# Will this change to a Trainium2 kernel pass its check?

The kernel runs 3 model parts in a row (tinystar, lstm, stablelm) on the 8 cores of one Trainium2 chip. It is written with Tile and Bass and kept as a source tree under src/, which a build step joins into one file. The check builds it, runs it in the instruction-level simulator with the race detector on, and compares the outputs with a reference. The source before the change passes.

## The change

~~~diff
--- a/src/tinystar/attend.py
+++ b/src/tinystar/attend.py
@@ -5,12 +5,13 @@
 from src.tinystar.config import E, GROUPS, JT, PER, ROWS, upper
 FIRST = {3: 0, 2: 6, 1: 2, 0: 0}
 LATER = {3: 0, 1: 2, 2: 0, 0: 2}
+UNITS = ((6, 7), (4, 5), (3,), (2,), (1,), (0,))
 class Attend:
     def __init__(self, s, arena, c, p, l):
         self.s, self.nc, self.arena, self.c, self.p, self.l = s, s.lanes.nc, arena, c, p, l
         self.scored, self.topped, self.based, self.turned, self.weighed, self.mixed = ({} for _ in range(6))
         self.divided, self.back = {}, {}
-        self.tiles = []
+        self.units = []
         self.readers = {}
     def claim(self, *banks):
         for bank in banks:
@@ -62,37 +63,42 @@
         n = moves.copy_after(s, s.act, p.qt[E:E + 1, g, cols], ps[:, cols], (s.pe, s.pe.mark(last)))
         self.based.update({(g, m): n for m in tiles})
         self.readers[3] = (s.act, n)
-    def turn(self, g, j):
-        s, nc, p, first = self.s, self.nc, self.p, j // 2
-        bank = 4 + len(self.tiles) % 2
-        self.tiles.append((g, j))
+    def turn(self, g, unit):
+        s, nc, p, first = self.s, self.nc, self.p, unit[0] // 2
+        bank, width = 4 + len(self.units) % 2, 512 - first * P
+        self.units.append((g, unit))
         self.claim(bank)
         s.pe.wait(s.act, max(self.keyed, *(self.based[g, m] for m in range(first, 4))))
-        ps = self.arena.bank(bank)[:, 0:512 - first * P]
-        nc.tensor.matmul(ps, lhsT=p.kt[:, j, :], rhs=p.qt[:, g, first * P:], start=True, stop=False)
-        self.turned[g, j] = s.pe.mark(nc.tensor.matmul(ps[:, 0:P], lhsT=self.c.ident[:], rhs=p.maskt[:, j % 2, :], start=False, stop=True))
-    def weigh(self, g, j):
-        s, p, n = self.s, self.p, self.tiles.index((g, j))
-        bank, cols = 4 + n % 2, 512 - j // 2 * P
-        s.act.wait(s.pe, self.turned[g, j])
+        ps = self.arena.bank(bank)[:, 0:len(unit) * width].rearrange("p (j n) -> p j n", n=width)
+        for i, j in enumerate(unit):
+            nc.tensor.matmul(ps[:, i], lhsT=p.kt[:, j, :], rhs=p.qt[:, g, first * P:], start=i == 0, stop=False, skip_group_check=True)
+        mask = p.maskt[:, unit[0] % 2:unit[0] % 2 + len(unit), :]
+        last = nc.tensor.matmul(ps[:, :, 0:P], lhsT=self.c.ident[:], rhs=mask, start=False, stop=True, skip_group_check=True)
+        self.turned[g, unit] = s.pe.mark(last)
+    def weigh(self, g, unit):
+        s, p, n = self.s, self.p, self.units.index((g, unit))
+        bank, cols = 4 + n % 2, len(unit) * (512 - unit[0] // 2 * P)
+        s.act.wait(s.pe, self.turned[g, unit])
         if n >= 4:
-            s.act.wait(s.pe, self.mixed[self.tiles[n - 4]])
-        self.weighed[g, j] = s.act.mark(self.nc.scalar.activation(p.pt[n % 4][:, 0:cols], self.arena.bank(bank)[:, 0:cols], Act.Exp))
-        self.readers[bank] = (s.act, self.weighed[g, j])
-    def mix(self, g, j):
-        s, nc, p, n = self.s, self.nc, self.p, self.tiles.index((g, j))
-        bank, first, weights = 6 + g % 2, j // 2, p.pt[n % 4]
-        s.pe.wait(s.act, max(self.weighed[g, j], self.valued))
-        if j == JT - 1:
+            s.act.wait(s.pe, self.mixed[self.units[n - 4]])
+        self.weighed[g, unit] = s.act.mark(self.nc.scalar.activation(p.pt[n % 4][:, 0:cols], self.arena.bank(bank)[:, 0:cols], Act.Exp))
+        self.readers[bank] = (s.act, self.weighed[g, unit])
+    def mix(self, g, unit):
+        s, nc, p, n = self.s, self.nc, self.p, self.units.index((g, unit))
+        bank, first, new = 6 + g % 2, unit[0] // 2, unit == UNITS[0]
+        s.pe.wait(s.act, max(self.weighed[g, unit], self.valued))
+        if new:
             self.claim(bank)
-        for m in range(first, 4):
-            last = nc.tensor.matmul(self.arena.bank(bank)[:, m * P:m * P + E + 1], lhsT=weights[:, (m - first) * P:(m - first + 1) * P],
-                                    rhs=p.vt[:, j, 0:E + 1], start=j == JT - 1, stop=j == 0 and m == 3, skip_group_check=True)
-        self.mixed[g, j] = s.pe.mark(last)
+        for i, j in enumerate(unit):
+            for m in range(first, 4):
+                at = (i * (4 - first) + m - first) * P
+                last = nc.tensor.matmul(self.arena.bank(bank)[:, m * P:m * P + E + 1], lhsT=p.pt[n % 4][:, at:at + P], rhs=p.vt[:, j, 0:E + 1],
+                                        start=new and i == 0, stop=j == 0 and m == 3, skip_group_check=True)
+        self.mixed[g, unit] = s.pe.mark(last)
     def divide(self, g):
         s, nc, p = self.s, self.nc, self.p
         ps = self.arena.bank(6 + g % 2).rearrange("p (m n) -> p m n", n=P)
-        s.dve.wait(s.pe, self.mixed[g, 0])
+        s.dve.wait(s.pe, self.mixed[g, UNITS[-1]])
         s.dve.mark(nc.vector.reciprocal(p.inv[:], ps[:, :, E]))
         s.dve.wait_self()
         if g:
@@ -129,26 +135,30 @@
         a.keys()
         a.score(0, 2)
         a.top(0, 2)
+        warm(s, arena, 4, c.ident[:], p.qt[:, 0, :], 2)
         a.base(0, [3])
-        a.values()
         both = lambda g, m: (lambda: a.score(g, m), lambda: a.top(g, m))
-        behind = {(0, 7): both(0, 1), (0, 6): (lambda: a.base(0, [2]), *both(0, 0)), (0, 5): (lambda: a.base(0, [1]),),
-                  (0, 4): both(1, 3), (0, 3): (lambda: a.base(0, [0]), *both(1, 1)), (0, 2): both(1, 2), (0, 1): both(1, 0),
-                  (0, 0): (lambda: a.base(1, range(4)),),
-                  (1, 6): (lambda: a.settle(0), *both(2, 3)), (1, 5): both(2, 1), (1, 4): both(2, 2), (1, 3): both(2, 0),
-                  (1, 1): (lambda: a.base(2, range(4)),), (2, 6): (lambda: a.settle(1),)}
+        base = lambda g, *tiles: (lambda: a.base(g, tiles),)
+        behind = {
+            (0, 0): (a.values, *both(0, 1)), (0, 1): both(0, 0), (0, 2): both(1, 3),
+            (0, 3): (*both(1, 1), *base(1, 3)), (0, 4): both(1, 2), (0, 5): (*both(1, 0), *base(1, 0, 1, 2)),
+            (1, 0): both(2, 3), (1, 1): (lambda: a.settle(0), *both(2, 1)), (1, 2): (*base(2, 3), *both(2, 2)), (1, 3): both(2, 0),
+            (1, 5): base(2, 0, 1, 2), (2, 1): (lambda: a.settle(1),)}
+        before = {(0, 1): base(0, 2), (0, 2): base(0, 1), (0, 4): base(0, 0)}
         last = None
         for g in range(GROUPS):
-            for j in reversed(range(JT)):
-                a.turn(g, j)
-                a.weigh(g, j)
-                for do in behind.get((g, j), ()):
+            for u, unit in enumerate(UNITS):
+                for do in before.get((g, u), ()):
+                    do()
+                a.turn(g, unit)
+                a.weigh(g, unit)
+                for do in behind.get((g, u), ()):
                     do()
                 if last:
                     a.mix(*last)
-                if g and j == JT - 1:
+                if g and u == 0:
                     a.divide(g - 1)
-                last = (g, j)
+                last = (g, unit)
         a.mix(*last)
         a.divide(GROUPS - 1)
         warm(s, arena, 0, c.ident[:], p.qt[:, 0, :], 3)
~~~

## Review

The change groups the key tiles of attention into units and moves the steps of the pipeline. What does the unchanged src/tinystar/attend.py set for banks, readers, waits and the order of the steps?

~~~text
$ cat -n src/tinystar/attend.py | sed -n '1,80p'
1	from src.common import moves
2	from src.common.order import Section
3	from src.common.types import P, Act, Alu, Axis
4	from src.common.warm import warm
5	from src.tinystar.config import E, GROUPS, JT, PER, ROWS, upper
6	FIRST = {3: 0, 2: 6, 1: 2, 0: 0}
7	LATER = {3: 0, 1: 2, 2: 0, 0: 2}
8	class Attend:
9	    def __init__(self, s, arena, c, p, l):
10	        self.s, self.nc, self.arena, self.c, self.p, self.l = s, s.lanes.nc, arena, c, p, l
11	        self.scored, self.topped, self.based, self.turned, self.weighed, self.mixed = ({} for _ in range(6))
12	        self.divided, self.back = {}, {}
13	        self.tiles = []
14	        self.readers = {}
15	    def claim(self, *banks):
16	        for bank in banks:
17	            if bank in self.readers:
18	                self.s.pe.wait(*self.readers[bank])
19	    def keys(self):
20	        s, p, kvall = self.s, self.p, self.p.kvall[self.l]
21	        for lane, t, rows in ((s.act, p.kt, slice(0, E)), (s.dve, p.vrow, slice(E, P))):
22	            for j in (4, 0):
23	                src = kvall[rows].rearrange("p r (j i) -> p j r i", i=16)[:, j:j + 4]
24	                n = moves.copy(s, lane, t[rows, j:j + 4, :].rearrange("p j (r i) -> p j r i", i=16), src)
25	            s.done(lane, t, kvall)
26	        self.keyed, self.rowed = s.act.n, n
27	    def values(self):
28	        s, p, high, ps = self.s, self.p, slice(E, P), self.arena.bank16(5)
29	        s.pe.wait(s.dve, self.rowed)
30	        n = moves.turn(s, self.c, ps, [p.vrow[high, j, :] for j in range(JT)], high)
31	        self.valued = moves.copy_after(s, s.act, p.vt[:, :, 0:E], ps[:, 0:JT * E].rearrange("p (j e) -> p j e", e=E), (s.pe, n))
32	        self.readers[5] = (s.act, self.valued)
33	    def score(self, g, m):
34	        s, nc, p = self.s, self.nc, self.p
35	        bank = (LATER if g else FIRST)[m]
36	        self.claim(bank, *([bank + 1] if m > 1 else []))
37	        lhs = p.qt[:, g, m * P:(m + 1) * P]
38	        keys = p.kvall[self.l][:].rearrange("p r (j i) -> p j r i", i=16)
39	        nj = 2 * m + 2
40	        for b in range(0, nj, 4):
41	            tiles, last = min(4, nj - b), b + 4 >= nj
42	            out = self.arena.bank(bank + b // 4)
43	            nc.tensor.matmul(out[:, 0:tiles * P], lhsT=lhs, rhs=keys[:, b:b + tiles], start=True, stop=not last)
44	        self.scored[g, m] = s.pe.mark(nc.tensor.matmul(out[:, (tiles - 2) * P:tiles * P], lhsT=self.c.ident[:], rhs=p.mask[:], start=False, stop=True))
45	    def top(self, g, m):
46	        s, bank = self.s, (LATER if g else FIRST)[m]
47	        s.dve.wait(s.pe, self.scored[g, m])
48	        ps = self.arena.bank(bank, 2 if m > 1 else 1)
49	        col = self.p.top[:, 4 * g + m:4 * g + m + 1]
50	        n = self.topped[g, m] = s.dve.mark(self.nc.vector.reduce_max(col, ps[:, 0:(2 * m + 2) * P], axis=Axis.X, negate=True))
51	        for b in range(bank, bank + (2 if m > 1 else 1)):
52	            self.readers[b] = (s.dve, n)
53	    def base(self, g, tiles):
54	        s, nc, p = self.s, self.nc, self.p
55	        cols = slice(tiles[0] * P, (tiles[-1] + 1) * P)
56	        ps = self.arena.bank(3)[E:E + 1, :]
57	        self.claim(3)
58	        s.pe.wait(s.dve, max(self.topped[g, m] for m in tiles))
59	        for m in tiles:
60	            last = nc.tensor.matmul(ps[:, m * P:(m + 1) * P], lhsT=p.top[:, 4 * g + m:4 * g + m + 1], rhs=self.c.ident[:], start=m == tiles[0],
61	                                    stop=m == tiles[-1], skip_group_check=True)
62	        n = moves.copy_after(s, s.act, p.qt[E:E + 1, g, cols], ps[:, cols], (s.pe, s.pe.mark(last)))
63	        self.based.update({(g, m): n for m in tiles})
64	        self.readers[3] = (s.act, n)
65	    def turn(self, g, j):
66	        s, nc, p, first = self.s, self.nc, self.p, j // 2
67	        bank = 4 + len(self.tiles) % 2
68	        self.tiles.append((g, j))
69	        self.claim(bank)
70	        s.pe.wait(s.act, max(self.keyed, *(self.based[g, m] for m in range(first, 4))))
71	        ps = self.arena.bank(bank)[:, 0:512 - first * P]
72	        nc.tensor.matmul(ps, lhsT=p.kt[:, j, :], rhs=p.qt[:, g, first * P:], start=True, stop=False)
73	        self.turned[g, j] = s.pe.mark(nc.tensor.matmul(ps[:, 0:P], lhsT=self.c.ident[:], rhs=p.maskt[:, j % 2, :], start=False, stop=True))
74	    def weigh(self, g, j):
75	        s, p, n = self.s, self.p, self.tiles.index((g, j))
76	        bank, cols = 4 + n % 2, 512 - j // 2 * P
77	        s.act.wait(s.pe, self.turned[g, j])
78	        if n >= 4:
79	            s.act.wait(s.pe, self.mixed[self.tiles[n - 4]])
80	        self.weighed[g, j] = s.act.mark(self.nc.scalar.activation(p.pt[n % 4][:, 0:cols], self.arena.bank(bank)[:, 0:cols], Act.Exp))
~~~

The second half of the change rewrites the schedule of the attention steps. What do the remaining lines of src/tinystar/attend.py hold for divide, settle and the order of the schedule?

~~~text
$ cat -n src/tinystar/attend.py | sed -n '81,160p'
81	        self.readers[bank] = (s.act, self.weighed[g, j])
82	    def mix(self, g, j):
83	        s, nc, p, n = self.s, self.nc, self.p, self.tiles.index((g, j))
84	        bank, first, weights = 6 + g % 2, j // 2, p.pt[n % 4]
85	        s.pe.wait(s.act, max(self.weighed[g, j], self.valued))
86	        if j == JT - 1:
87	            self.claim(bank)
88	        for m in range(first, 4):
89	            last = nc.tensor.matmul(self.arena.bank(bank)[:, m * P:m * P + E + 1], lhsT=weights[:, (m - first) * P:(m - first + 1) * P],
90	                                    rhs=p.vt[:, j, 0:E + 1], start=j == JT - 1, stop=j == 0 and m == 3, skip_group_check=True)
91	        self.mixed[g, j] = s.pe.mark(last)
92	    def divide(self, g):
93	        s, nc, p = self.s, self.nc, self.p
94	        ps = self.arena.bank(6 + g % 2).rearrange("p (m n) -> p m n", n=P)
95	        s.dve.wait(s.pe, self.mixed[g, 0])
96	        s.dve.mark(nc.vector.reciprocal(p.inv[:], ps[:, :, E]))
97	        s.dve.wait_self()
98	        if g:
99	            s.dve.wait(s.pe, self.back[g - 1])
100	        self.divided[g] = s.dve.mark(nc.vector.tensor_tensor(p.quotient[:], ps[:, :, 0:E], p.inv[:].unsqueeze(2).to_broadcast([P, 4, E]), Alu.mult))
101	        self.readers[6 + g % 2] = (s.dve, self.divided[g])
102	    def settle(self, g):
103	        s, nc, p = self.s, self.nc, self.p
104	        ps = self.arena.bank16(3)[0:E, 0:4 * P]
105	        out, ident = ps.rearrange("p (h m i) -> p m h i", h=PER, i=ROWS), self.c.ident[:].rearrange("p (h i) -> p h i", i=ROWS)
106	        self.claim(3)
107	        s.pe.wait(s.dve, self.divided[g])
108	        for m in range(4):
109	            last = nc.tensor.transpose(out[:, m], p.quotient[:, m, :], ident)
110	        self.back[g] = s.pe.mark(last)
111	        heads = [upper(4 * g + h) for h in range(PER)]
112	        for u in sorted({u for u, _ in heads}):
113	            h0, n = [u for u, _ in heads].index(u), sum(v == u for v, _ in heads)
114	            k = heads[h0][1]
115	            src = ps[:, h0 * P:(h0 + n) * P].rearrange("p (h i) -> p h i", i=P)
116	            self.readers[3] = (s.dve, moves.copy_after(s, s.dve, p.mix[u * E:(u + 1) * E, k:k + n, :], src, (s.pe, self.back[g])))
117	    def finish(self):
118	        s, p, (b01, b23, b45, b67) = self.s, self.p, self.arena.pairs
119	        s.done(s.pe, p.qt, p.kt, p.kvall[self.l], p.vrow, p.vt, p.top, p.mask, p.maskt, p.quotient, self.c.ident, *p.pt, b01, b23, b45, b67)
120	        s.done(s.act, p.vt, p.qt, *p.pt, b23, b45)
121	        s.done(s.dve, p.mix, p.top, p.inv, p.quotient, b01, b23, b67)
122	def run(lanes, arena, c, p, l, stream, loads):
123	    with Section(lanes, f"attend{l}") as s:
124	        a = Attend(s, arena, c, p, l)
125	        a.score(0, 3)
126	        s.sp.wait(s.pe, a.scored[0, 3])
127	        stream.pump(s, loads)
128	        a.top(0, 3)
129	        a.keys()
130	        a.score(0, 2)
131	        a.top(0, 2)
132	        a.base(0, [3])
133	        a.values()
134	        both = lambda g, m: (lambda: a.score(g, m), lambda: a.top(g, m))
135	        behind = {(0, 7): both(0, 1), (0, 6): (lambda: a.base(0, [2]), *both(0, 0)), (0, 5): (lambda: a.base(0, [1]),),
136	                  (0, 4): both(1, 3), (0, 3): (lambda: a.base(0, [0]), *both(1, 1)), (0, 2): both(1, 2), (0, 1): both(1, 0),
137	                  (0, 0): (lambda: a.base(1, range(4)),),
138	                  (1, 6): (lambda: a.settle(0), *both(2, 3)), (1, 5): both(2, 1), (1, 4): both(2, 2), (1, 3): both(2, 0),
139	                  (1, 1): (lambda: a.base(2, range(4)),), (2, 6): (lambda: a.settle(1),)}
140	        last = None
141	        for g in range(GROUPS):
142	            for j in reversed(range(JT)):
143	                a.turn(g, j)
144	                a.weigh(g, j)
145	                for do in behind.get((g, j), ()):
146	                    do()
147	                if last:
148	                    a.mix(*last)
149	                if g and j == JT - 1:
150	                    a.divide(g - 1)
151	                last = (g, j)
152	        a.mix(*last)
153	        a.divide(GROUPS - 1)
154	        warm(s, arena, 0, c.ident[:], p.qt[:, 0, :], 3)
155	        a.settle(GROUPS - 1)
156	        a.finish()
~~~

The places of the tiles the change touches are unknown. Which lines of src/ name the tiles pt, maskt, kt, vt, inv and the helper warm?

~~~text
$ grep -rnE '\b(pt|maskt|kt|vt|inv)\b|def warm|warm\(' src
src/tinystar/start.py:12:    nc.gpsimd.memset(p.kt[E:P, :, :], 1.0)
src/tinystar/start.py:13:    nc.gpsimd.memset(p.vt[:, :, E:], 1.0)
src/tinystar/start.py:22:    moves.copy_after(s, s.act, p.maskt[:].rearrange("p j n -> p (j n)"), ps, (s.pe, n))
src/tinystar/start.py:24:    s.done(s.act, p.maskt, arena.pairs[3])
src/tinystar/plan.py:16:        self.kt = act.take("ts_kt", [P, JT, P], BF16)
src/tinystar/plan.py:19:        self.vt = act.take("ts_vt", [P, JT, E + 2], BF16)
src/tinystar/plan.py:24:        self.pt = [act.take(f"ts_pt{i}", [P, 512], BF16) for i in range(4)]
src/tinystar/plan.py:25:        self.inv = act.take("ts_inv", [P, 4], F32)
src/tinystar/plan.py:33:        self.maskt = late.take("ts_maskt", [P, 2, P], BF16)
src/tinystar/ffn.py:50:        warm(s, arena, 0, c.ident[:], w_o[:, 0, 0:512], 0 if l else 7)
src/tinystar/attend.py:21:        for lane, t, rows in ((s.act, p.kt, slice(0, E)), (s.dve, p.vrow, slice(E, P))):
src/tinystar/attend.py:31:        self.valued = moves.copy_after(s, s.act, p.vt[:, :, 0:E], ps[:, 0:JT * E].rearrange("p (j e) -> p j e", e=E), (s.pe, n))
src/tinystar/attend.py:72:        nc.tensor.matmul(ps, lhsT=p.kt[:, j, :], rhs=p.qt[:, g, first * P:], start=True, stop=False)
src/tinystar/attend.py:73:        self.turned[g, j] = s.pe.mark(nc.tensor.matmul(ps[:, 0:P], lhsT=self.c.ident[:], rhs=p.maskt[:, j % 2, :], start=False, stop=True))
src/tinystar/attend.py:80:        self.weighed[g, j] = s.act.mark(self.nc.scalar.activation(p.pt[n % 4][:, 0:cols], self.arena.bank(bank)[:, 0:cols], Act.Exp))
src/tinystar/attend.py:84:        bank, first, weights = 6 + g % 2, j // 2, p.pt[n % 4]
src/tinystar/attend.py:90:                                    rhs=p.vt[:, j, 0:E + 1], start=j == JT - 1, stop=j == 0 and m == 3, skip_group_check=True)
src/tinystar/attend.py:96:        s.dve.mark(nc.vector.reciprocal(p.inv[:], ps[:, :, E]))
src/tinystar/attend.py:100:        self.divided[g] = s.dve.mark(nc.vector.tensor_tensor(p.quotient[:], ps[:, :, 0:E], p.inv[:].unsqueeze(2).to_broadcast([P, 4, E]), Alu.mult))
src/tinystar/attend.py:119:        s.done(s.pe, p.qt, p.kt, p.kvall[self.l], p.vrow, p.vt, p.top, p.mask, p.maskt, p.quotient, self.c.ident, *p.pt, b01, b23, b45, b67)
src/tinystar/attend.py:120:        s.done(s.act, p.vt, p.qt, *p.pt, b23, b45)
src/tinystar/attend.py:121:        s.done(s.dve, p.mix, p.top, p.inv, p.quotient, b01, b23, b67)
src/tinystar/attend.py:154:        warm(s, arena, 0, c.ident[:], p.qt[:, 0, :], 3)
src/common/warm.py:1:def warm(s, arena, bank, lhs, rhs, n):
~~~

The lines of src/tinystar/attend.py show claim waiting on readers of this section, while warm is set in src/common/warm.py. Hazards named: bank 4 written by warm before the first Attend.claim of it, qt read by warm before base writes row E, and start=False on a fresh part of a bank. Does warm wait for anything?

~~~text
$ cat -n src/common/warm.py | sed -n '1,30p'
1	def warm(s, arena, bank, lhs, rhs, n):
2	    s.claim(s.pe, bank)
3	    for _ in range(n):
4	        last = s.lanes.nc.tensor.matmul(arena.bank(bank), lhsT=lhs, rhs=rhs, start=True, stop=True)
5	    if n:
6	        s.pe.mark(last)
7	        s.done(s.pe, arena.pairs[bank // 2])
~~~

In src/common/warm.py warm claims only credits of its own section. The attend section opens with Section from src/common/order.py, and the printed lines did not show what it orders at entry. Does Section make the first access of each engine wait for readers of the banks in the section before?

~~~text
$ cat -n src/common/order.py | sed -n '1,80p'
1	class Lane:
2	    def __init__(self, engine, sem):
3	        self.engine, self.sem, self.n, self.seen = engine, sem, 0, {}
4	    def mark(self, inst, by=1):
5	        inst.then_inc(self.sem, by)
6	        self.n += by
7	        return self.n
8	    def wait(self, other, n):
9	        if n > self.seen.get(other, 0):
10	            self.engine.wait_ge(other.sem, n)
11	            self.seen[other] = n
12	    def wait_self(self):
13	        self.wait(self, self.n)
14	class Lanes:
15	    def __init__(self, tc):
16	        nc = tc.nc
17	        self.tc, self.nc = tc, nc
18	        self.pe = Lane(nc.tensor, tc.alloc_semaphore("lane_pe"))
19	        self.act = Lane(nc.scalar, tc.alloc_semaphore("lane_act"))
20	        self.dve = Lane(nc.vector, tc.alloc_semaphore("lane_dve"))
21	        self.pool = Lane(nc.gpsimd, tc.alloc_semaphore("lane_pool"))
22	        self.sp = Lane(nc.sync, None)
23	        self.dmas = []
24	    def dma(self, name):
25	        lane = Lane(None, self.tc.alloc_semaphore(name))
26	        self.dmas.append(lane)
27	        return lane
28	class Section:
29	    def __init__(self, lanes, name):
30	        self.lanes, self.name, self.keys, self.credits, self.arrivals = lanes, name, {}, {}, {}
31	        self.ends, self.hands = {}, []
32	        self.pe, self.act, self.dve, self.pool, self.sp = lanes.pe, lanes.act, lanes.dve, lanes.pool, lanes.sp
33	    def _all(self):
34	        return [self.pe, self.act, self.dve, self.pool, self.sp, *self.lanes.dmas]
35	    def __enter__(self):
36	        for lane in self._all():
37	            lane.n, lane.seen = 0, {}
38	        self.guard = self.lanes.tc.tile_critical(name=self.name, done=self.keys)
39	        self.guard.__enter__()
40	        return self
41	    def done(self, lane, *tensors):
42	        self.ends.setdefault(lane, {}).update((t.name, t) for t in tensors)
43	    def hand(self, lane, *tensors, skip=0):
44	        self.hands.append((lane, lane.n + skip, tensors))
45	    def give(self, what, lane, n=None):
46	        self.credits.setdefault(what, []).append((lane, lane.n if n is None else n))
47	    def claim(self, lane, *what):
48	        for one in what:
49	            for other, n in self.credits.pop(one, ()):
50	                lane.wait(other, n)
51	    def arrived(self, lane, tensor):
52	        for dma, n in self.arrivals.get(tensor.name, ()):
53	            lane.wait(dma, n)
54	    def load(self, lane, out, in_, *tensors, engine=None, run=None):
55	        cap = {"max_dma_last_dim": run} if run else {}
56	        n = lane.mark((engine or self.lanes.nc.sync).dma_start(out=out, in_=in_, **cap), 16)
57	        if tensors:
58	            self.done(lane, *tensors)
59	        return n
60	    def __exit__(self, *args):
61	        if args[0] is None:
62	            for lane, n, tensors in self.hands:
63	                self.keys.setdefault((lane.sem, min(n, lane.n)), []).extend(t[:] for t in tensors)
64	            for lane in self._all():
65	                if lane.n:
66	                    self.keys.setdefault((lane.sem, lane.n), []).extend(t[:] for t in self.ends.get(lane, {}).values())
67	        return self.guard.__exit__(*args)
~~~

Section.__enter__ resets counts and opens tile_critical, so entry order lies there. The tile qt was not in the grep for the other tiles, so its writers outside src/tinystar/attend.py are not printed yet. Which lines of src/ write or read qt, and does any of them fill row E before warm reads it?

~~~text
$ grep -rnE '\bqt\b' src
src/tinystar/layers.py:13:            lanes.nc.gpsimd.memset(p.qt[E:E + 1, :, :], 0.0)
src/tinystar/start.py:11:    nc.gpsimd.memset(p.qt[E:P, :, :], 0.0)
src/tinystar/project.py:40:            dst = p.qt[0:E, h // PER, :].rearrange("p (m h i) -> p m h i", h=PER, i=ROWS)[:, :, h % PER, :]
src/tinystar/project.py:51:    s.done(s.dve, p.qt, p.vec[l])
src/tinystar/project.py:52:    s.done(s.act, p.qt, p.vec[l])
src/tinystar/plan.py:15:        self.qt = act.take("ts_qt", [P, GROUPS, 512], BF16)
src/tinystar/attend.py:37:        lhs = p.qt[:, g, m * P:(m + 1) * P]
src/tinystar/attend.py:62:        n = moves.copy_after(s, s.act, p.qt[E:E + 1, g, cols], ps[:, cols], (s.pe, s.pe.mark(last)))
src/tinystar/attend.py:72:        nc.tensor.matmul(ps, lhsT=p.kt[:, j, :], rhs=p.qt[:, g, first * P:], start=True, stop=False)
src/tinystar/attend.py:119:        s.done(s.pe, p.qt, p.kt, p.kvall[self.l], p.vrow, p.vt, p.top, p.mask, p.maskt, p.quotient, self.c.ident, *p.pt, b01, b23, b45, b67)
src/tinystar/attend.py:120:        s.done(s.act, p.vt, p.qt, *p.pt, b23, b45)
src/tinystar/attend.py:154:        warm(s, arena, 0, c.ident[:], p.qt[:, 0, :], 3)
~~~

The second key tile of a unit is written with start=False on a part of the bank that the unit's start=True matmul does not write, and the lines read so far do not show the meaning. Which lines of docs/ speak of start, accumulate flags or the pending state of a bank?

~~~text
$ grep -rnE 'start=|pending|accumulat.*(bank|flag|group)|skip_group_check' docs
(library or docs, not printed)
~~~

The grep in docs/ pointed to docs/trainium-docs/memories/02-psum.md, lines 105 to 170: a start clears the written bits of the whole bank on the quadrants of out. What do these lines say of a skipped group check and of a later start=False?

~~~text
$ cat -n docs/trainium-docs/memories/02-psum.md | sed -n '105,175p'
(library or docs, not printed)
~~~

The PSUM page says a start clears the bits of the whole bank on the quadrants that it writes, a later start=False overwrites where the bit is clear and adds where it is set, and skip_group_check opts a matmul out of the group check, so the unit scores come out defined. The grep for qt pointed to src/tinystar/project.py lines 40 to 52 as writers of qt rows 0 to E. Which engines read banks 4 and 5 there, and what do s.hand and s.done release at the end?

~~~text
$ cat -n src/tinystar/project.py | sed -n '1,75p'
1	from src.common import norm
2	from src.common.order import Section
3	from src.common.types import P, Act, Alu
4	from src.tinystar.config import B_A, B_KV, B_Q, D, E, G_A, HALF, HEADS, KT, PER, ROWS, SCALE
5	def normed(s, arena, c, p, l, gain, bias):
6	    vec = p.vec[l]
7	    ready = norm.centre(s, p.xn[:, 0:HALF], p.x[0][:], p)
8	    ready = norm.centre(s, p.xn[:, HALF:D], p.x[1][:], p)
9	    tiles = []
10	    for h, lane in enumerate((s.dve, s.act)):
11	        ps = arena.bank16(6 + h)
12	        n = norm.turn(s, c, 6 + h, ps, [p.xn[:, k::KT] for k in range(3 * h, 3 * h + 3)], ready)
13	        lane.wait(s.pe, n)
14	        for i in range(3):
15	            k = 3 * h + i
16	            out = norm.scale(s, lane, p.ht[:, k, :], ps[:, i * P:(i + 1) * P], vec[:, gain + k:gain + k + 1], vec[:, bias + k:bias + k + 1])
17	            tiles.append((lane, out))
18	    return tiles
19	def chain(s, out, weights, p, tiles):
20	    for k in range(KT):
21	        s.pe.wait(*tiles[k])
22	        last = s.lanes.nc.tensor.matmul(out, lhsT=weights(k), rhs=p.ht[:, k, :], start=k == 0, stop=k == KT - 1)
23	    return s.pe.mark(last)
24	def keys_values(s, arena, p, l, tiles):
25	    out = arena.bank(0)[:, 0:P]
26	    n = chain(s, out, lambda k: p.wkv[l][:, k, :], p, tiles)
27	    s.dve.wait(s.pe, n)
28	    s.dve.mark(s.lanes.nc.vector.tensor_scalar(p.kv[:], out, p.vec[l][:, B_KV:B_KV + 1], None, Alu.add))
29	    s.hand(s.dve, p.kv)
30	    s.done(s.dve, arena.pairs[0])
31	    s.done(s.pe, p.wkv[l], arena.pairs[0])
32	def queries(s, arena, p, l, w, tiles):
33	    nc = s.lanes.nc
34	    for n in range(HEADS // 2):
35	        out = arena.bank(2 + n)[:, 0:P]
36	        s.claim(s.pe, 2 + n)
37	        ready = chain(s, out, lambda k: w[:, k, n * P:(n + 1) * P], p, tiles)
38	        for half, lane in enumerate((s.act, s.dve)):
39	            h, rows = 2 * n + half, slice(half * E, (half + 1) * E)
40	            dst = p.qt[0:E, h // PER, :].rearrange("p (m h i) -> p m h i", h=PER, i=ROWS)[:, :, h % PER, :]
41	            src, bias = out[rows].rearrange("p (m i) -> p m i", i=ROWS), p.vec[l][rows, B_Q + h:B_Q + h + 1]
42	            lane.wait(s.pe, ready)
43	            if half:
44	                lane.mark(nc.vector.tensor_scalar(dst, src, SCALE, bias, Alu.mult, Alu.add))
45	            else:
46	                lane.mark(nc.scalar.activation(dst, src, Act.Identity, bias=bias, scale=SCALE))
47	            s.give(2 + n, lane)
48	            s.done(lane, arena.pairs[1 + n // 2])
49	    p.slots.free(s, w)
50	    s.done(s.pe, p.ht, *arena.pairs[1:])
51	    s.done(s.dve, p.qt, p.vec[l])
52	    s.done(s.act, p.qt, p.vec[l])
53	def run(lanes, arena, c, p, l, cached):
54	    norm.power(lanes, c, p)
55	    with Section(lanes, f"project{l}") as s:
56	        if l:
57	            cached.turn(s, 3, (s.act,))
58	        tiles = normed(s, arena, c, p, l, G_A, B_A)
59	        s.done(s.dve, p.mv, p.xn, *p.x)
60	        keys_values(s, arena, p, l, tiles)
61	        s.done(s.pe, p.xn, c.ident)
62	        queries(s, arena, p, l, p.slots.take(), tiles)
63	        if l:
64	            cached.turn(s, 4)
65	        s.done(s.dve, p.ht, p.rstd)
66	        s.done(s.act, p.ht)
~~~

In src/tinystar/project.py ACT and DVE read banks 2 to 7 in queries and list the pairs in done, and layer 1 adds cached.turn. The grep for qt showed a memset of row E at src/tinystar/layers.py line 13, outside the attention section. In which order do the sections and this memset stand for the two layers?

~~~text
$ cat -n src/tinystar/layers.py | sed -n '1,40p'
1	from src.tinystar import attend, ffn, project, start
2	from src.tinystar.config import E, LAYERS
3	def run(lanes, arena, c, p, stream, exchange, ins, between, before_last, keys):
4	    gap, vectors = start.run(lanes, arena, c, p, stream, ins)
5	    for l in range(LAYERS):
6	        project.run(lanes, arena, c, p, l, keys)
7	        exchange.gather(p.kvall[l][:], p.kv[:])
8	        if l == 0:
9	            start.later(lanes, arena, c, p, ins, gap, vectors)
10	        attend.run(lanes, arena, c, p, l, stream, (7, 12)[l])
11	        if l == 0:
12	            start.second_vectors(lanes, arena, c, p)
13	            lanes.nc.gpsimd.memset(p.qt[E:E + 1, :, :], 0.0)
14	            between()
15	        else:
16	            before_last()
17	        ffn.run(lanes, arena, c, p, l, keys, stream, ((1, 8), (1, 12))[l])
~~~

The printed lines of src/tinystar/layers.py show between and before_last run after attention, and project running before it with the keys object. Section.__enter__ delegates the entry order to tile_critical. Which lines of docs/ describe tile_critical with done?

~~~text
$ grep -rnE 'tile_critical|done=' docs
(library or docs, not printed)
~~~

The grep in docs/ pointed to docs/trainium-docs/programming-models/02-tile.md lines 118 to 165 for sections with done. Where does an engine wait in such a section: at entry, or at its own first use of a tensor?

~~~text
$ cat -n docs/trainium-docs/programming-models/02-tile.md | sed -n '116,166p'
(library or docs, not printed)
~~~

The Tile page says that with done= Tile has a body instruction wait for prior work on its tensors, while the kernel orders the body's instructions among themselves, so warm is ordered after bank 4's readers in the sections before. Inside the section, the order for bank 4 from warm to the first weigh is PE program order, then the turned mark that ACT awaits. Does the changed kernel pass the check?

## Verdict

1. The change packs key tiles into six units per group, splits base, moves values behind the first unit, and adds warm on bank 4.
2. Warm comes before the first Attend.claim of bank 4. In a section with done, Tile makes body instructions wait for earlier work on their tensors; project.py lines 48-52 list the pair and qt. Row E is set by start.py line 11 and layers.py line 13. The later base copy waits for a PE mark behind warm.
3. One start per unit: 02-psum.md says it clears the whole bank's bits on the quadrants it writes, so the second tile overwrites and the masks add. Unit (4,5) takes 2*256=512 columns, exactly a bank and a pt tile. Mask indices stay j%2.
4. Mix starts once, at j=6, m=3; j=7 then adds. Bank 6 or 7 is claimed first.
5. Values now fills bank 5 after the first unit; readers[5] makes the second unit wait for its copy. From the third unit on, turn waits for the weigh that last read its bank, and pt reuse waits for mixed of n-4.
6. Each base follows its tops and precedes its turns: (0,3), (0,2), (0,1), (1,3), (0,0), (1,0..2), (2,3), (2,0..2). Row E columns of groups 1 and 2 change after their scores. Settle follows divide, so waits name earlier marks and no cycle forms.
7. The weightiest risk, the strided mask matmul, is not closed by a read shape check; shapes agree, so acceptance is likely.

Forecast: passes.

## The check

~~~text
tile_stack_tinystar_lstm_stablelm.py: 35 modules, 1534 lines
Relative error of output 0 in the simulator: 4.513e-03
Relative error of output 1 in the simulator: 4.832e-03
Relative error of output 2 in the simulator: 5.940e-03
1 passed
~~~

## What the pass rests on

The changed kernel passed, with relative errors from 4.513e-03 to 5.940e-03, so the strided mask matmul was accepted too. From the third unit on, the waits for weigh on banks 4 and 5, like the pt waits, repeat an order that mix and PE's program order already give. The wait of the first turn, unit (6, 7) of group 0, for the copy of base(0, [3]) has no such double. Does removing the wait for the base copies from turn fail by the race detector?

The wait in turn guards row E of qt. The change puts base(0, 2), base(0, 1) and base(0, 0) directly ahead of turns that read the columns which the ACT copy of base has just been asked to write. Waiting for keyed alone covers the copies of kt, which ACT makes earlier. PE would then read row E of qt while ACT may still be writing it, first in turn of group 0, unit (6, 7), after base(0, [3]). The race detector should report this pair.

~~~diff
--- a/src/tinystar/attend.py
+++ b/src/tinystar/attend.py
@@ -68,7 +68,7 @@
         bank, width = 4 + len(self.units) % 2, 512 - first * P
         self.units.append((g, unit))
         self.claim(bank)
-        s.pe.wait(s.act, max(self.keyed, *(self.based[g, m] for m in range(first, 4))))
+        s.pe.wait(s.act, self.keyed)
         ps = self.arena.bank(bank)[:, 0:len(unit) * width].rearrange("p (j n) -> p j n", n=width)
         for i, j in enumerate(unit):
             nc.tensor.matmul(ps[:, i], lhsT=p.kt[:, j, :], rhs=p.qt[:, g, first * P:], start=i == 0, stop=False, skip_group_check=True)
~~~

Data race: the run should stop with RaceCondition on ts_qt, between the ACT copy in base and a PE matmul in turn, likely in attention of layer 0.

~~~text
tile_stack_tinystar_lstm_stablelm.py: 35 modules, 1534 lines
E   concourse.bass_interp.WorkerRaceCondition: Worker process crashed during simulation: 1 (exit code 1), 2 (exit code 1), 3 (exit code 1), 4 (exit code 1), 5 (exit code 1), 6 (exit code 1), 7 (exit code 1), 8 (exit code 1)
E   Worker 1 raised bass_rust.RaceCondition: Single-core race (core 0)
E   WRITE(timed_kernel/ts_qt_102) without proper synchronization with prior op READ(timed_kernel/ts_qt_102) which is PE instruction #62, but this WRITE is only synchronized with PE instructions through #60.
E   Prior Instruction I-480 :  PE Matmult out=[dt.float32@banks45_set+128:[[1024, 128], [1, 128]]] in=[dt.bfloat16@timed_kernel/ts_qt_102_set+384:[[1536, 128], [1, 128]], dt.bfloat16@timed_kernel/ts_kt_103_set+896:[[1024, 128], [1, 128]]] start_tensor_calc=False stop_tensor_calc=False tile_size=(128, 128) tile_position=(0, 0)  layer=timed_kernel
E   Current Instruction I-477 : ACT TensorCopy wait:S[lane_pe]>=15 out=[dt.bfloat16@timed_kernel/ts_qt_102_set+98688:[[1536, 1], [1, 128]]] in=[dt.float32@banks23_set+66432:[[1024, 1], [1, 128]]]  update:S[lane_act]++1 layer=timed_kernel
E   Prior READ AP: PhysicalAccessPattern(ap=[[1536, 128], [1, 128]], offset=384, dtype=dt.bfloat16, dynamic_ap_info=None, memref='timed_kernel/ts_qt_102', memsetref='timed_kernel/ts_qt_102_set', shape_register=None, bass_ap=None)
E   Current WRITE AP: PhysicalAccessPattern(ap=[[1536, 1], [1, 128]], offset=98688, dtype=dt.bfloat16, dynamic_ap_info=None, memref='timed_kernel/ts_qt_102', memsetref='timed_kernel/ts_qt_102_set', shape_register=None, bass_ap=None)
E   Shadow view of prior READ:200
E   Shadow view of current WRITE:224
E   Prior Instruction Traceback:
E     File "test_sim_stack_tinystar_lstm_stablelm.py", line 1161, in test_tile_stack_tinystar_lstm_stablelm
E       _rtest()
E     File "test_sim_stack_tinystar_lstm_stablelm.py", line 867, in test_tile_stack_tinystar_lstm_stablelm
E       _ret = tile_stack_tinystar_lstm_stablelm_kernel(tc, ins, outs)
E     File "src/main.py:9, in tile_stack_tinystar_lstm_stablelm_kernel
E       schedule__run(tc, ins, outs)
E     File "src/schedule.py:50, in schedule__run
E       tinystar_layers__run(lanes, arena, c, ts, stream, exchange, ins, between, before_last, keys)
E     File "src/tinystar/layers.py:10, in tinystar_layers__run
E       tinystar_attend__run(lanes, arena, c, p, l, stream, (7, 12)[l])
E     File "src/tinystar/attend.py:153, in tinystar_attend__run
E       a.turn(g, unit)
E     File "src/tinystar/attend.py:74, in turn
E       nc.tensor.matmul(ps[:, i], lhsT=p.kt[:, j, :], rhs=p.qt[:, g, first * common_types__P:], start=i == 0, stop=False, skip_group_check=True)
E   Current Instruction Traceback:
E     File "test_sim_stack_tinystar_lstm_stablelm.py", line 1161, in test_tile_stack_tinystar_lstm_stablelm
E       _rtest()
E     File "test_sim_stack_tinystar_lstm_stablelm.py", line 867, in test_tile_stack_tinystar_lstm_stablelm
E       _ret = tile_stack_tinystar_lstm_stablelm_kernel(tc, ins, outs)
E     File "src/main.py:9, in tile_stack_tinystar_lstm_stablelm_kernel
E       schedule__run(tc, ins, outs)
E     File "src/schedule.py:50, in schedule__run
E       tinystar_layers__run(lanes, arena, c, ts, stream, exchange, ins, between, before_last, keys)
E     File "src/tinystar/layers.py:10, in tinystar_layers__run
E       tinystar_attend__run(lanes, arena, c, p, l, stream, (7, 12)[l])
E     File "src/tinystar/attend.py:139, in tinystar_attend__run
E       a.base(0, [3])
E     File "src/tinystar/attend.py:63, in base
E       n = common_moves__copy_after(s, s.act, p.qt[tinystar_config__E:tinystar_config__E + 1, g, cols], ps[:, cols], (s.pe, s.pe.mark(last)))
E     File "src/common/moves.py:15, in common_moves__copy_after
...
E     File "src/common/moves.py:11, in common_moves__copy
E       return lane.mark((nc.scalar.copy if lane is s.act else nc.vector.tensor_copy)(out, in_))
E   caused by RuntimeError: in instruction I-477: OpDebugInfo(OpDebugInfoData { op_name: None, tensorizer_id: None, filename: Some("tile_stack_tinystar_lstm_stablelm.py"), lineno: Some(223), bass_funcname: Some("common_moves__copy"), kernel_name: Some("test_tile_stack_tinystar_lstm_stablelm:timed_kernel"), 
E   (The other workers' errors are in this exception's `raised`, and on stderr.)
1 failed
~~~

## Why

In src/tinystar/attend.py, turn makes PE wait on lane_act for the largest of keyed and the based counts of the column tiles it reads, so the ACT copies of base into row E of those columns of qt precede its matmuls. With that wait the changed kernel passed; with it cut down to keyed, worker 1 raised RaceCondition on ts_qt: the ACT copy of base(0, [3]) against a matmul of turn, both on the 128 columns from 384. That pair does not isolate the moved base calls, and no run isolates the moved values, the units, the single start per unit or warm on bank 4. To carry away: where this wait in turn covered the base copies of the columns of qt that turn read, the kernel passed, and where it named keyed alone, the race detector stopped it.

Read before the verdict: src/tinystar/attend.py:1-80, src/tinystar/attend.py:81-160, src/common/warm.py:1-30, src/common/order.py:1-80, docs/trainium-docs/memories/02-psum.md:105-175, src/tinystar/project.py:1-75, src/tinystar/layers.py:1-40, docs/trainium-docs/programming-models/02-tile.md:116-166.
